# Will this change to a Trainium2 kernel pass its check?

The kernel runs 3 model parts in a row (lintf, moonenc, read2) on the 8 cores of one Trainium2 chip. It is written with Tile and Bass and kept as a source tree under src/, which a build step joins into one file. The check builds it, runs it in the instruction-level simulator with the race detector on, and compares the outputs with a reference. The source before the change passes.

## The change

~~~diff
--- a/src/moonenc/layer.py
+++ b/src/moonenc/layer.py
@@ -1,6 +1,5 @@
 from src.common import exchange
 from src.moonenc import attend, enter, prepare, tail
-from src.moonenc.config import HEAD
 def tables(k, t):
     prepare.tables(k, t)
 def heads(k, t):
@@ -8,7 +7,7 @@
 def enter_and_share(k, t, l, rows, beside=None):
     with exchange.open_(k, 1, t.got) as cc:
         enter.run(k, t, l, rows, beside)
-        gain = exchange.scatter(cc, 0, t.got[:HEAD], t.out[:], "R e S n t -> S e R n t")
+        gain = exchange.scatter(cc, 0, t.got[:], t.out[:], "R e S n t -> S e R n t")
         exchange.arrived(cc, 0, gain, t.got)
 def attend_and_share(k, t, l):
     with exchange.open_(k, 1, t.mixA) as cc:
--- a/src/moonenc/plan.py
+++ b/src/moonenc/plan.py
@@ -17,7 +17,7 @@
         ("out", "live", 4096, (52, 8, 3, 96), BF),
         ("vB", "live", 4608, (52, 768), BF),
         ("gT", "live", 0, (128, 13, 96), BF),
-        ("got", "live", 9216, (128, 8, 3, 96), BF),
+        ("got", "live", 9216, (52, 8, 3, 96), BF),
         ("kB", "live", 13824, (128, 768), BF),
         ("qB", "live", 15360, (128, 768), BF),
         ("V", "live", 16896, (128, 6, 53), BF),
--- a/src/moonenc/prepare.py
+++ b/src/moonenc/prepare.py
@@ -9,10 +9,7 @@
         put.then_inc(k.e0, 1)
         nc.gpsimd.wait_ge(k.e0, 1)
         nc.gpsimd.memset(t.hT[96:, 3, :], 1.0).then_inc(k.e0, 1)
-        nc.gpsimd.wait_ge(k.e0, 2)
-        for rows in (slice(32, 64), slice(64, 128)):
-            nc.gpsimd.memset(t.got[rows, :, 0, :], 0.0).then_inc(k.e0, 1)
-        done[(k.e0, 4)] = [t.tab, t.raw, t.hT, t.got]
+        done[(k.e0, 2)] = [t.tab, t.raw, t.hT]
         whole(done)
 def heads(k, t):
     nc, done = k.nc, {}
--- a/src/moonenc/scores.py
+++ b/src/moonenc/scores.py
@@ -3,10 +3,10 @@
 from src.moonenc.config import HALF, HEAD, MAX_ROW
 ROWS = PSUM["moon.rows"]
 def order_queries(k, t):
-    k.nc.vector.tensor_copy(t.qB[:HEAD].rearrange("p (r t) -> p r t", r=8), t.got[:HEAD, :, 1, :]).then_inc(k.e0, 1)
+    k.nc.vector.tensor_copy(t.qB[:HEAD].rearrange("p (r t) -> p r t", r=8), t.got[:, :, 1, :]).then_inc(k.e0, 1)
 def order(k, t):
     for dst, n in ((t.kB, 0), (t.vB, 2)):
-        k.nc.gpsimd.tensor_copy(dst[:HEAD].rearrange("p (r t) -> p r t", r=8), t.got[:HEAD, :, n, :]).then_inc(k.e1, 1)
+        k.nc.gpsimd.tensor_copy(dst[:HEAD].rearrange("p (r t) -> p r t", r=8), t.got[:, :, n, :]).then_inc(k.e1, 1)
 def multiply(k, t, i):
     k.nc.tensor.wait_ge(k.e0, 1)
     if i >= 2:
@@ -14,7 +14,7 @@
     warm.inline(k, 2 * (i % 2), 1)
     for c in range(2):
         out = k.banks[2 * (i % 2) + c][:, 128 * (1 - c):128 * (1 - c) + HALF].rearrange("p (r t) -> p r t", r=4)
-        put = k.nc.tensor.matmul(out, t.qB[:, 128 * i:128 * i + 128], t.got[:, 4 * c:4 * c + 4, 0, :], start=True, stop=True)
+        put = k.nc.tensor.matmul(out, t.qB[:HEAD, 128 * i:128 * i + 128], t.got[:, 4 * c:4 * c + 4, 0, :], start=True, stop=True)
     put.then_inc(k.score, 1)
 def maximum(k, t, i):
     k.nc.vector.wait_ge(k.score, i + 1)
--- a/src/schedule.py
+++ b/src/schedule.py
@@ -30,12 +30,12 @@
     lintf.fold_up(k, lt)
     lintf.project_and_share(k, lt)
     warm.run(k, 4, 10)
+    moonenc.tables(k, mt)
     up, dn = moonenc_plan.mlp_loads(mt, ins, 0)[:2], moonenc_plan.mlp_loads(mt, ins, 0)[2:]
     n = weights.run("load_moon0", n, up, pace=1)
     n = weights.run("load_table2", n, dn + tables[2:4], pace=2)
     lintf.expand_and_share(k, lt)
     table.run(k, rt, 2)
-    moonenc.tables(k, mt)
     lintf.finish(k, lt)
     n = weights.run("load_table4", n, tables[4:], pace=3)
     moonenc.enter_and_share(k, mt, 0, lt.y0[0], lintf.second_half(k, lt, mt.x))
~~~

## Review

The change moves moonenc.tables ahead of the load_moon0 loads in src/schedule.py. The question: what is the full order of calls in src/schedule.py around that move?

~~~text
$ cat -n src/schedule.py | sed -n '1,75p'
1	from src.common import constants, core, norms, stream, warm
2	from src.lintf import layer as lintf
3	from src.lintf import plan as lintf_plan
4	from src.moonenc import layer as moonenc
5	from src.moonenc import plan as moonenc_plan
6	from src.read2 import layer as read2
7	from src.read2 import plan as read2_plan
8	from src.read2 import table
9	def run(tc, ins, outs):
10	    k = core.Core(tc)
11	    k.const, k.norm = constants.place(k), norms.place(k)
12	    lt, mt, rt = lintf_plan.place(k), moonenc_plan.place(k), read2_plan.place(k)
13	    with tc.manual_schedule():
14	        program(k, lt, mt, rt, ins, outs)
15	    k.close()
16	def program(k, lt, mt, rt, ins, outs):
17	    weights = stream.Stream(k)
18	    tables = read2_plan.table_loads(rt, ins)
19	    weights.vectors("load_vectors", constants.early_loads(k.const, ins))
20	    n = weights.run("load_first", 0, lintf_plan.first_loads(lt, ins), queues=2)
21	    pid = k.nc.sync.partition_id()
22	    norms.prepare(k)
23	    constants.prepare(k)
24	    n = weights.run("load_lintf", n, lintf_plan.later_loads(lt, ins) + moonenc_plan.qkvo_loads(mt, ins, 0))
25	    small = lintf_plan.own_loads(lt, ins, pid) + constants.late_loads(k.const, ins) + moonenc_plan.angle_loads(mt, ins, pid)
26	    n = weights.run("load_small", n, small)
27	    lintf.attend_and_share(k, lt)
28	    warm.run(k, 3, 5)
29	    constants.turn_late(k)
30	    lintf.fold_up(k, lt)
31	    lintf.project_and_share(k, lt)
32	    warm.run(k, 4, 10)
33	    up, dn = moonenc_plan.mlp_loads(mt, ins, 0)[:2], moonenc_plan.mlp_loads(mt, ins, 0)[2:]
34	    n = weights.run("load_moon0", n, up, pace=1)
35	    n = weights.run("load_table2", n, dn + tables[2:4], pace=2)
36	    lintf.expand_and_share(k, lt)
37	    table.run(k, rt, 2)
38	    moonenc.tables(k, mt)
39	    lintf.finish(k, lt)
40	    n = weights.run("load_table4", n, tables[4:], pace=3)
41	    moonenc.enter_and_share(k, mt, 0, lt.y0[0], lintf.second_half(k, lt, mt.x))
42	    moonenc.heads(k, mt)
43	    y0 = lintf.keep_rows(k, lt)
44	    table.run(k, rt, 3)
45	    warm.run(k, 4, 5)
46	    moonenc.attend_and_share(k, mt, 0)
47	    warm.run(k, 4, 18)
48	    moonenc.finish(k, mt, 0)
49	    n = weights.run("load_moon1", n, moonenc_plan.loads(mt, ins, 1) + tables[:2], pace=4)
50	    moonenc.enter_and_share(k, mt, 1, mt.x)
51	    table.run(k, rt, 4)
52	    warm.run(k, 4, 5)
53	    moonenc.attend_and_share(k, mt, 1)
54	    table.run(k, rt, 5)
55	    warm.run(k, 4, 4)
56	    moonenc.finish(k, mt, 1)
57	    n = weights.run("load_read", n, read2_plan.mlp_loads(rt, ins), pace=5)
58	    read2.fold(k, rt)
59	    read2.enter_and_share(k, rt, mt.x)
60	    read2.clear(k, rt)
61	    moonenc.round_rows(k, mt)
62	    table.run(k, rt, 0)
63	    read2.gate_and_share(k, rt)
64	    table.run(k, rt, 1)
65	    read2.sum_and_share(k, rt)
66	    warm.run(k, 4, 16)
67	    halves = [(y0[:, 512 * c:512 * c + 512], outs[0][:, 512 * c:512 * c + 512]) for c in range(2)]
68	    read2.read_and_share(k, rt, halves, (mt.y1[:], outs[1]))
69	    warm.run(k, 2, 26)
70	    read2.finish(k, rt, outs[2])
~~~

src/schedule.py puts moonenc.tables at line 38, after table.run at line 37 and lintf.expand_and_share at line 36; the change moves it between warm.run at line 32 and the loads at lines 33 to 35. The question: which tiles lie where in src/moonenc/plan.py, and which share bytes?

~~~text
$ cat -n src/moonenc/plan.py | sed -n '1,80p'
1	import concourse.bass as bass
2	from src.common.core import BF, F32
3	from src.moonenc.config import KP
4	def place(k):
5	    rows = [(f"w_{n}{l}", "moon", 3328 * j, (KP, 4, 416), BF) for j, n in enumerate("qkv") for l in range(2)]
6	    rows += [(f"w_o{l}", "moon", 9984, (52, 8, 416), BF) for l in range(2)]
7	    for l in range(2):
8	        at = 16640 + 24960 * l
9	        rows += [
10	            (f"w_up{l}", "moon", at, (KP + 1, 4, 1664), BF),
11	            (f"w_dn{l}", "moon", at + 13312, (128, 13, 416), BF),
12	            (f"b_dn{l}", "moon", at + 24128, (1, 416), BF),
13	        ]
14	    return k.arena.place_all("moon", rows + [
15	        ("pT", "live", 0, (128, 2, 6, 384), BF),
16	        ("turn", "live", 0, (96, 4, 8, 16, 2), F32),
17	        ("out", "live", 4096, (52, 8, 3, 96), BF),
18	        ("vB", "live", 4608, (52, 768), BF),
19	        ("gT", "live", 0, (128, 13, 96), BF),
20	        ("got", "live", 9216, (128, 8, 3, 96), BF),
21	        ("kB", "live", 13824, (128, 768), BF),
22	        ("qB", "live", 15360, (128, 768), BF),
23	        ("V", "live", 16896, (128, 6, 53), BF),
24	        ("mix", "live", 17536, (128, 6, 52), BF),
25	        ("mixT", "live", 18176, (52, 8, 96), BF),
26	        ("hd_k", "live", 17952, (96, 8, 52), BF),
27	        ("hd_q", "live", 18784, (96, 8, 52), BF),
28	        ("mixA", "live", 19712, (52, 8, 96), BF),
29	        ("h", "live", 21248, (96, 416), BF),
30	        ("hT", "live", 22080, (128, 4, 96), BF),
31	        ("x", "live", 22848, (96, 416), F32),
32	        ("nm", "live", 24512, (128, 6), BF),
33	        ("inv", "live", 24544, (128, 6), F32),
34	        ("tab", "live", 24576, (96, 2, 16, 2), F32),
35	        ("raw", "live", 24832, (96, 2, 16), BF),
36	        ("y1", "live", 21248, (96, 416), BF),
37	    ])
38	def weight(t, name, l):
39	    return getattr(t, f"{name}{l}")
40	def loads(t, ins, l):
41	    return qkvo_loads(t, ins, l) + mlp_loads(t, ins, l)
42	def qkvo_loads(t, ins, l):
43	    out = []
44	    for n in "kqv":
45	        w = weight(t, f"w_{n}", l)
46	        out.append((w, w[:], ins[f"moonenc_w_{n}"][l].rearrange("(p k) n -> p k n", p=KP)))
47	    w = weight(t, "w_o", l)
48	    return out + [(w, w[:], ins["moonenc_w_o"][l].rearrange("(h e) n -> e h n", h=8))]
49	def mlp_loads(t, ins, l):
50	    up, dn, bd = (weight(t, n, l) for n in ("w_up", "w_dn", "b_dn"))
51	    return [
52	        (up, up[:KP], ins["moonenc_w_up"][l].rearrange("(p k) n -> p k n", p=KP)),
53	        (up, up[KP:, 3, :], ins["moonenc_b_up"][l].rearrange("(o n) -> o n", o=1)),
54	        (dn, dn[:], ins["moonenc_w_down"][l].rearrange("(k p) n -> p k n", p=128)),
55	        (bd, bd[:], ins["moonenc_b_down"][l].rearrange("(o n) -> o n", o=1)),
56	    ]
57	def angle_loads(t, ins, pid):
58	    return [(t.raw, t.raw[16 * i:16 * i + 16, j, :], ins[n][bass.ds(pid * 16 + 128 * i, 16), :])
59	            for j, n in enumerate(("moonenc_cos", "moonenc_sin")) for i in range(6)]
~~~

The question: which instructions does tables in src/moonenc/prepare.py issue, on which engines, and which waits stand in it?

~~~text
$ cat -n src/moonenc/prepare.py | sed -n '1,60p'
1	from src.common.core import whole
2	from src.moonenc.config import HEAD, KP, MAX_ROW
3	def tables(k, t):
4	    nc, done = k.nc, {}
5	    with k.tc.tile_critical(name="moon_tables", done=done):
6	        for j in range(2):
7	            for e in range(2):
8	                put = nc.gpsimd.tensor_copy(t.tab[:, j, :, e], t.raw[:, j, :])
9	        put.then_inc(k.e0, 1)
10	        nc.gpsimd.wait_ge(k.e0, 1)
11	        nc.gpsimd.memset(t.hT[96:, 3, :], 1.0).then_inc(k.e0, 1)
12	        nc.gpsimd.wait_ge(k.e0, 2)
13	        for rows in (slice(32, 64), slice(64, 128)):
14	            nc.gpsimd.memset(t.got[rows, :, 0, :], 0.0).then_inc(k.e0, 1)
15	        done[(k.e0, 4)] = [t.tab, t.raw, t.hT, t.got]
16	        whole(done)
17	def heads(k, t):
18	    nc, done = k.nc, {}
19	    with k.tc.tile_critical(name="moon_heads", done=done):
20	        nc.gpsimd.memset(t.V[:, :, HEAD:HEAD + 1], 1.0).then_inc(k.e0, 1)
21	        nc.gpsimd.wait_ge(k.e0, 1)
22	        for rows in (t.qB, t.kB):
23	            nc.gpsimd.memset(rows[32:64, :], 0.0).then_inc(k.e0, 1)
24	            nc.gpsimd.wait_ge(k.e0, 2 if rows is t.qB else 4)
25	            nc.gpsimd.memset(rows[64:, :], 0.0).then_inc(k.e0, 1)
26	        nc.gpsimd.wait_ge(k.e0, 5)
27	        nc.gpsimd.memset(t.kB[MAX_ROW:MAX_ROW + 1, :], 1.0).then_inc(k.e0, 1)
28	        done[(k.e0, 6)] = [t.V, t.kB, t.qB]
29	        whole(done)
30	assert KP >= 96
~~~

src/moonenc/plan.py puts hT at 22080, tab at 24576, raw at 24832 and got at 9216 of the region live; tables in src/moonenc/prepare.py reads raw and writes tab, hT and got with gpsimd, and counts k.e0. The question: which tiles of src/lintf/plan.py lie over those bytes?

~~~text
$ cat -n src/lintf/plan.py | sed -n '1,70p'
1	import concourse.bass as bass
2	from src.common.core import BF, F32
3	def place(k):
4	    t = k.arena.place_all("lintf", [
5	        *((f"x{i}", "table", 2048 * i, (128, 1024), BF) for i in range(6)),
6	        ("hT", "table", 12288, (128, 8, 768), BF),
7	        ("w_qkv", "table", 24576, (128, 3, 8, 128), BF),
8	        ("h", "table", 30720, (128, 3, 1024), BF),
9	        ("elu", "table", 36864, (128, 4, 384), F32),
10	        ("w_g", "table", 43008, (128, 3, 8, 128), BF),
11	        ("b_v2", "table", 49664, (1, 128), BF),
12	        ("w_o", "flip", 0, (128, 8, 1024), BF),
13	        ("w_up", "flip", 16384, (128, 8, 512), BF),
14	        ("b_up", "flip", 54272, (128, 4), F32),
15	        ("w_dn", "flip", 24576, (128, 4, 1024), BF),
16	        *((f"h2A{c}", "flip", 32768 + 3072 * c, (128, 8, 2, 96), BF) for c in range(4)),
17	        ("hidT", "flip", 45056, (128, 4, 6, 128), BF),
18	        ("qT", "flip", 51200, (128, 768), BF),
19	        ("kT", "flip", 52736, (128, 768), BF),
20	        ("part", "flip", 0, (96, 8, 1024), BF),
21	        ("sT", "live", 0, (128, 2, 2688), BF),
22	        *((f"yp{i}", "live", 2048 * i, (128, 1024), BF) for i in range(6)),
23	        ("va", "live", 12288, (128, 6, 2, 65), BF),
24	        ("mix", "live", 13856, (128, 6, 128), BF),
25	        ("mixT", "mail", 0, (128, 8, 6, 16), BF),
26	        ("mixA", "mail", 1856, (128, 8, 96), BF),
27	        ("res", "live", 13856, (96, 1024), F32),
28	        *((f"h2T{c}", "mail", 384 * c, (128, 2, 96), BF) for c in range(4)),
29	        ("xr", "live", 21152, (96, 1024), BF),
30	        ("h2", "live", 19616, (96, 1024), BF),
31	        *((f"y0_{c}", "flip", 16384 + 1024 * c, (96, 512), BF) for c in range(2)),
32	    ])
33	    t.x = [getattr(t, f"x{i}") for i in range(6)]
34	    t.y0 = [t.y0_0, t.y0_1]
35	    t.h2A, t.h2T = [t.h2A0, t.h2A1, t.h2A2, t.h2A3], [t.h2T0, t.h2T1, t.h2T2, t.h2T3]
36	    t.yp = [getattr(t, f"yp{i}") for i in range(6)]
37	    return t
38	def first_loads(t, ins):
39	    x = ins["lintf_x"]
40	    loads = [(t.x[i], t.x[i][:], x[128 * i:128 * i + 128, :]) for i in range(6)]
41	    qkv = [(t.w_qkv, t.w_qkv[:, j], ins["lintf_" + n].rearrange("(p k) n -> p k n", p=128)) for j, n in enumerate(("w_q", "w_k", "w_v"))]
42	    return loads + qkv
43	def later_loads(t, ins):
44	    loads = []
45	    for w, n, order, parts in ((t.w_o, "w_o", "(k p)", 4), (t.w_up, "w_mup", "(p k)", 2), (t.w_dn, "w_mdown", "(k p)", 2)):
46	        src = ins["lintf_" + n].rearrange(f"{order} n -> p k n", p=128)
47	        step = src.shape[1] // parts
48	        loads += [(w, w[:, c * step:(c + 1) * step, :], src[:, c * step:(c + 1) * step, :]) for c in range(parts)]
49	    return loads
50	def own_loads(t, ins, pid):
51	    return [(t.xr, t.xr[16 * i:16 * i + 16, :], ins["lintf_x"][bass.ds(pid * 16 + 128 * i, 16), :]) for i in range(6)]
~~~

The change also drops the rows of got beyond 52 in src/moonenc/plan.py and restricts the qB operand to HEAD rows in src/moonenc/scores.py. The question: which rows of qB, kB and got are read and written in src/moonenc/scores.py, and on which engines?

~~~text
$ cat -n src/moonenc/scores.py | sed -n '1,80p'
1	from src.common.arena import PSUM
2	from src.common import flips, softmax, warm
3	from src.moonenc.config import HALF, HEAD, MAX_ROW
4	ROWS = PSUM["moon.rows"]
5	def order_queries(k, t):
6	    k.nc.vector.tensor_copy(t.qB[:HEAD].rearrange("p (r t) -> p r t", r=8), t.got[:HEAD, :, 1, :]).then_inc(k.e0, 1)
7	def order(k, t):
8	    for dst, n in ((t.kB, 0), (t.vB, 2)):
9	        k.nc.gpsimd.tensor_copy(dst[:HEAD].rearrange("p (r t) -> p r t", r=8), t.got[:HEAD, :, n, :]).then_inc(k.e1, 1)
10	def multiply(k, t, i):
11	    k.nc.tensor.wait_ge(k.e0, 1)
12	    if i >= 2:
13	        k.nc.tensor.wait_ge(k.score_d, i - 1)
14	    warm.inline(k, 2 * (i % 2), 1)
15	    for c in range(2):
16	        out = k.banks[2 * (i % 2) + c][:, 128 * (1 - c):128 * (1 - c) + HALF].rearrange("p (r t) -> p r t", r=4)
17	        put = k.nc.tensor.matmul(out, t.qB[:, 128 * i:128 * i + 128], t.got[:, 4 * c:4 * c + 4, 0, :], start=True, stop=True)
18	    put.then_inc(k.score, 1)
19	def maximum(k, t, i):
20	    k.nc.vector.wait_ge(k.score, i + 1)
21	    softmax.lowest(k, t.nm[:, i:i + 1], k.pairs[PSUM["moon.scores"][i % 2]][:, 128:896]).then_inc(k.score_d, 1)
22	def flip(k, t, c):
23	    k.nc.tensor.wait_ge(k.score_d, 3 * c + 3)
24	    if c:
25	        k.nc.tensor.wait_ge(k.flip_a, 2)
26	    for j in range(3):
27	        i = 3 * c + j
28	        put = k.nc.tensor.transpose(k.half(ROWS)[MAX_ROW:MAX_ROW + 1, 128 * j:128 * j + 128], t.nm[:, i:i + 1], k.const.ident[:])
29	    put.then_inc(k.flip, 1)
30	def keep(k, t, c):
31	    engine, event = ((k.nc.scalar, k.flip_a), (k.nc.vector, k.flip_d))[c]
32	    row = slice(MAX_ROW, MAX_ROW + 1)
33	    engine.wait_ge(k.flip, 2 + c)
34	    flips.copy_out(engine, t.qB[row, HALF * c:HALF * c + HALF], k.half(ROWS)[row, :HALF]).then_inc(event, 1)
~~~

Hazard one: with the plans, xr (live 21152 to 23200, 96 rows) lies over hT (22080 to 22848). The order of blocks is known from src/schedule.py, but the bodies are not. The question: which tiles do project_and_share and expand_and_share use in src/lintf/layer.py?

~~~text
$ cat -n src/lintf/layer.py | sed -n '1,75p'
1	from src.common import exchange
2	from src.common.core import BF, whole
3	from src.lintf import attend, fold, mlp, outproj
4	from src.lintf import finish as last
5	def attend_and_share(k, t):
6	    with exchange.open_(k, 1, t.mixA) as cc:
7	        attend.run(k, t)
8	        gain = exchange.scatter(cc, 0, t.mixA[:], t.mixT[:].rearrange("p s i a -> p s (i a)"), "R p S t -> S p R t")
9	        exchange.arrived(cc, 0, gain, t.mixA)
10	def fold_up(k, t):
11	    done = {}
12	    with k.tc.tile_critical(name="lintf_fold", done=done):
13	        fold.up(k, t)
14	        fold.up_uses(k, t, done)
15	        whole(done)
16	def project_and_share(k, t):
17	    with exchange.open_(k, 5, *t.h2A) as cc:
18	        outproj.run(k, t)
19	        gains = {c: exchange.gather(cc, c, t.h2A[c][:], t.h2T[c][:], "R p k t -> S p R k t", sent=4) for c in mlp.ORDER}
20	        for c in mlp.ORDER:
21	            exchange.arrived(cc, c, gains[c], t.h2A[c])
22	        exchange.left(k, cc, 4, 4, *t.h2T)
23	def expand_and_share(k, t):
24	    with exchange.open_(k, 2, t.part) as cc:
25	        mlp.run(k, t)
26	        gain = 0
27	        for i in range(6):
28	            gain += exchange.scatter(cc, 0, t.part[16 * i:16 * i + 16], t.yp[i][:], "R (S a) n -> S a R n", sent=1)
29	        exchange.arrived(cc, 0, gain, t.part)
30	        exchange.left(k, cc, 1, 6, *t.yp)
31	def finish(k, t):
32	    last.first(k, t)
33	def second_half(k, t, x):
34	    return last.Second(k, t, x)
35	def keep_rows(k, t):
36	    rows = k.nc.dram_tensor("y0_mine", [96, 1024], BF)
37	    for c in range(2):
38	        k.nc.sync.dma_start(out=rows[:, 512 * c:512 * c + 512], in_=t.y0[c][:])
39	    return rows
~~~

Hazard two: remote writes into got (live 9216 to 13824) over yp and va once the memset of got is gone. The question: what do open_, scatter and arrived in src/common/exchange.py wait on?

~~~text
$ cat -n src/common/exchange.py | sed -n '1,80p'
1	from concourse import mybir
2	from concourse.replica_groups import get_cc_xor_peer_info
3	CORES = [list(range(8))]
4	BITS = mybir.dt.uint16
5	def open_(k, sems, *buffers):
6	    return k.tc.collective(replica_groups=CORES, shared_outs=[b[:] for b in buffers], sems=sems)
7	def gather(cc, n, into, source, pattern, sent=None):
8	    return cc.remote_dma_broadcast_einops(into, source, remote_sem=cc.sems[n], repeat=pattern, local_sem=cc.sems[sent] if sent else None)
9	def scatter(cc, n, into, source, pattern, sent=None):
10	    return cc.remote_dma_broadcast_einops(into, source, remote_sem=cc.sems[n], rearrange=pattern, local_sem=cc.sems[sent] if sent else None)
11	def to_first(k, cc, n, into, source):
12	    peers = {}
13	    for arm in k.tc.SwitchCoreId([mybir.EngineType.Pool]):
14	        rank = arm.logical % 8
15	        for r in range(8):
16	            peers[r] = get_cc_xor_peer_info(arm.logical - rank + r, r, node_id_4=arm.node_id_4)
17	        mine = peers[rank]
18	        cc.remote_dma(into[:, rank].bitcast(BITS), source[:].bitcast(BITS), remote_sem=cc.sems[n], pid=mine.peer_pid, routing_id=mine.peer_routing_id,
19	                      dma_engine_mask=mine.peer_dma_mask)
20	        if rank == 0:
21	            cc.wait_inc(cc.sems[n], sum(p.peer_dma_mask.bit_count() for p in peers.values()), acquire=[into[:]])
22	def arrived(cc, n, gain, *buffers):
23	    cc.wait_inc(cc.sems[n], gain, acquire=[b[:] for b in buffers])
24	def left(k, cc, n, sends, *sources):
25	    cc.wait_inc(cc.sems[n], sends * k.nc.gpsimd.remote_dma_broadcast_local_sem_inc, acquire_for_writing=[s[:] for s in sources],
26	                block_collective=True)
27	def release(cc, n, *buffers):
28	    return cc.remote_sem_update_broadcast(cc.sems[n], release=[b[:] for b in buffers]).ins.remote_sem_inc()
29	def credited(cc, n, gain):
30	    cc.wait_inc(cc.sems[n], gain, block_collective=True)
31	def rows_in_pieces(k, cc, first, slot, pieces, other, room):
32	    views = [view(slot, source) for source, _ in pieces]
33	    arrived(cc, first, gather(cc, first, views[0], pieces[0][0], "R p n -> S R p n"), slot)
34	    beside = view(room, other[0])
35	    arrived(cc, first + 1, gather(cc, first + 1, beside, other[0], "R p n -> S R p n"), room)
36	    store_rows(k, views[0], pieces[0][1])
37	    credit = release(cc, first + 2, slot)
38	    store_rows(k, beside, other[1])
39	    credited(cc, first + 2, credit)
40	    arrived(cc, first + 3, gather(cc, first + 3, views[1], pieces[1][0], "R p n -> S R p n"), slot)
41	    store_rows(k, views[1], pieces[1][1])
42	def view(slot, source):
43	    rows, width = source.shape
44	    return slot.rearrange("r n -> (r n)")[:8 * rows * width].rearrange("(r p n) -> r p n", r=8, p=rows)
45	def store_rows(k, every, out):
46	    rows = out.rearrange("(i r a) n -> i r a n", i=6, r=8)
47	    for i in range(6):
48	        k.nc.sync.dma_start(out=rows[i], in_=every[:, 16 * i:16 * i + 16, :])
~~~

The lines show tables waiting on gpsimd, and exchange.open_ handing the guard of got to tc.collective; tables now comes ahead of load_moon0. The question: which docs lines tell how critical blocks reuse semaphores?

~~~text
$ grep -rnE 'tile_critical|collective\(|block_collective|clobber_nop|shared_outs' docs
(library or docs, not printed)
~~~

The move of tables changes which blocks stand around it in the use of k.pace. The question: which lines of src use e0 or pace, and what are HEAD and MAX_ROW?

~~~text
$ grep -rnE 'k\.(e0|pace)\b|HEAD =|MAX_ROW =|HEAD, |KP =|KP,.*=' src
src/common/warm.py:11:        inline(k, bank, count).then_inc(k.e0, 1)
src/common/warm.py:12:        done[(k.e0, 1)] = [k.const.ident, k.banks[bank]]
src/common/stream.py:19:                k.nc.sync.wait_ge(k.pace, pace)
src/moonenc/config.py:4:KT, KP = 4, 104
src/moonenc/config.py:5:HEADS, HEAD = 8, 52
src/moonenc/config.py:9:MAX_ROW = 64
src/moonenc/weigh.py:4:from src.moonenc.config import HALF, HEAD, SCALE, TILES
src/moonenc/weigh.py:9:        put = k.nc.tensor.transpose(k.half(V_BANK)[:, HEAD * j:HEAD * j + HEAD], t.vB[:, 128 * j:128 * j + 128], k.const.ident[:HEAD, :HEAD])
src/moonenc/weigh.py:40:        put = k.nc.tensor.transpose(k.half(FLIP_BANKS[c])[:HEAD, 128 * j:128 * j + 128], t.mix[:, 3 * c + j, :], k.const.ident[:])
src/moonenc/weigh.py:45:    k.nc.scalar.copy(dst, k.half(FLIP_BANKS[c])[:HEAD, :HALF]).then_inc(k.flip_a, 1)
src/moonenc/enter.py:6:from src.moonenc.config import HEAD, HEADS, KP, KT, OWN, TURN, WIDTH
src/moonenc/enter.py:18:        put = product(k, k.banks[V_BANKS[g]][:HEAD, OWN * j:OWN * j + OWN], steps)
src/moonenc/enter.py:22:    src = k.banks[V_BANKS[g]][:HEAD, :4 * OWN].rearrange("p (h t) -> p h t", h=4)
src/moonenc/enter.py:50:    src = k.half(FLIP_BANKS[n])[:HEAD, :HEADS * OWN].rearrange("p (h t) -> p h t", h=HEADS)
src/moonenc/outproj.py:9:    nc.tensor.nop().then_inc(k.pace, 1)
src/moonenc/scores.py:3:from src.moonenc.config import HALF, HEAD, MAX_ROW
src/moonenc/scores.py:6:    k.nc.vector.tensor_copy(t.qB[:HEAD].rearrange("p (r t) -> p r t", r=8), t.got[:HEAD, :, 1, :]).then_inc(k.e0, 1)
src/moonenc/scores.py:9:        k.nc.gpsimd.tensor_copy(dst[:HEAD].rearrange("p (r t) -> p r t", r=8), t.got[:HEAD, :, n, :]).then_inc(k.e1, 1)
src/moonenc/scores.py:11:    k.nc.tensor.wait_ge(k.e0, 1)
src/moonenc/prepare.py:2:from src.moonenc.config import HEAD, KP, MAX_ROW
src/moonenc/prepare.py:9:        put.then_inc(k.e0, 1)
src/moonenc/prepare.py:10:        nc.gpsimd.wait_ge(k.e0, 1)
src/moonenc/prepare.py:11:        nc.gpsimd.memset(t.hT[96:, 3, :], 1.0).then_inc(k.e0, 1)
src/moonenc/prepare.py:12:        nc.gpsimd.wait_ge(k.e0, 2)
src/moonenc/prepare.py:14:            nc.gpsimd.memset(t.got[rows, :, 0, :], 0.0).then_inc(k.e0, 1)
src/moonenc/prepare.py:15:        done[(k.e0, 4)] = [t.tab, t.raw, t.hT, t.got]
src/moonenc/prepare.py:20:        nc.gpsimd.memset(t.V[:, :, HEAD:HEAD + 1], 1.0).then_inc(k.e0, 1)
src/moonenc/prepare.py:21:        nc.gpsimd.wait_ge(k.e0, 1)
src/moonenc/prepare.py:23:            nc.gpsimd.memset(rows[32:64, :], 0.0).then_inc(k.e0, 1)
src/moonenc/prepare.py:24:            nc.gpsimd.wait_ge(k.e0, 2 if rows is t.qB else 4)
src/moonenc/prepare.py:25:            nc.gpsimd.memset(rows[64:, :], 0.0).then_inc(k.e0, 1)
src/moonenc/prepare.py:26:        nc.gpsimd.wait_ge(k.e0, 5)
src/moonenc/prepare.py:27:        nc.gpsimd.memset(t.kB[MAX_ROW:MAX_ROW + 1, :], 1.0).then_inc(k.e0, 1)
src/moonenc/prepare.py:28:        done[(k.e0, 6)] = [t.V, t.kB, t.qB]
src/moonenc/attend.py:55:    done[(k.e0, 1)] = [t.got, t.qB]
src/read2/readout.py:44:    softmax.weights(k, t.alpha[:, c:c + 1], t.neg[:, c - 1:c], -1.0, t.neg[:, c:c + 1]).then_inc(k.e0, 1)
src/read2/readout.py:80:        nc.vector.wait_ge(k.e0, c)
src/read2/readout.py:151:    done[(k.e0, 3)] = []
src/read2/merge.py:9:        k.nc.gpsimd.memset(t.oA[:], 0.0).then_inc(k.e0, 1)
src/read2/merge.py:10:        k.nc.gpsimd.wait_ge(k.e0, 1)
(68 lines in all)
~~~

src/moonenc/config.py gives HEAD 52 and MAX_ROW 64, so row 64 of qB is outside the narrowed operand. The docs grep points to programming-models/02-tile.md lines 118 to 180. The question: what do these lines say on done and reuse of a semaphore?

~~~text
$ cat -n docs/trainium-docs/programming-models/02-tile.md | sed -n '112,184p'
(library or docs, not printed)
~~~

The moved block now stands on gpsimd between project_and_share and expand_and_share. The question: which tiles, semaphores and engines does src/lintf/outproj.py use?

~~~text
$ cat -n src/lintf/outproj.py | sed -n '10,62p'
10	        steps = [(t.mixA[:, r, :], t.w_o[:, r, cols]) for r in range(8)]
11	        product(k, k.banks[BANKS[c]][:OWN, :], [*steps, row_of_ones(k, OWN, k.const.b_o[:, cols])]).then_inc(k.mm, 1)
12	        if c == 0:
13	            k.nc.tensor.nop().then_inc(k.pace, 1)
14	def residual(k, t):
15	    for c in range(2):
16	        cols = slice(512 * c, 512 * c + 512)
17	        k.nc.vector.wait_ge(k.mm, c + 1)
18	        k.nc.vector.tensor_tensor(t.res[:, cols], k.banks[BANKS[c]][:OWN, :], t.xr[:, cols], op=Alu.add).then_inc(k.mm_d, 1)
19	        k.nc.vector.drain()
20	        norms.piece(k, 0, c, t.res[:, cols], OWN)
21	def normalize(k, t):
22	    nc, n = k.nc, k.norm
23	    norms.gather(k, 0, 2, OWN, EPS)
24	    norms.shift(k, 0, OWN)
25	    norms.scale(k, 0, t.h2[:, :512], t.res[:, :512], OWN, nc.scalar)
26	    nc.vector.drain()
27	    nc.vector.tensor_scalar(t.h2[:, 512:], t.res[:, 512:], n.root[:OWN, 0:1], n.shift[:OWN, 0:1],
28	                            op0=Alu.mult, op1=Alu.add).then_inc(k.e0, 1)
29	def flip(k, t):
30	    nc = k.nc
31	    nc.tensor.wait_ge(k.scaled, 1)
32	    nc.tensor.wait_ge(k.e0, 1)
33	    for g in range(2):
34	        flips.flip(k, FLIP_BANKS[g], [t.h2[:, n::KT] for n in range(4 * g, 4 * g + 4)], OWN).then_inc(k.flip, 1)
35	def keep(k, t):
36	    for c in range(4):
37	        engine, event = ((k.nc.scalar, k.flip_a), (k.nc.vector, k.flip_d))[c // 2]
38	        engine.wait_ge(k.flip, 1 + c // 2)
39	        src = k.half(FLIP_BANKS[c // 2])[:, 2 * OWN * (c % 2):2 * OWN * (c % 2) + 2 * OWN].rearrange("p (n t) -> p n t", n=2)
40	        flips.copy_out(engine, t.h2T[c][:], src).then_inc(event, 1)
41	def run(k, t):
42	    done, c, b = {}, k.const, k.banks
43	    with k.tc.tile_critical(name="lintf_project", done=done):
44	        touch(k.nc.scalar, t.h2, *t.h2T[:2])
45	        touch(k.nc.vector, t.res, t.h2, *t.h2T[2:])
46	        touch(k.nc.gpsimd, k.norm.root)
47	        multiply(k, t)
48	        residual(k, t)
49	        normalize(k, t)
50	        warm.inline(k, 4, 10)
51	        flip(k, t)
52	        keep(k, t)
53	        norms.finish(k, done, 1, t.res)
54	        done[(k.mm, 2)] = [t.mixA, t.w_o, c.ones, c.b_o, b[0], b[1]]
55	        done[(k.mm_d, 2)] = [t.xr, t.res, b[0], b[1]]
56	        done[(k.e0, 1)] = [t.res, t.h2, k.norm.root, k.norm.shift]
57	        done[(k.flip, 2)] = [t.h2, c.ident, b[2], b[3], b[4]]
58	        done[(k.flip_a, 1)], done[(k.flip_a, 2)] = [t.h2T[0]], [t.h2T[1], b[2]]
59	        done[(k.flip_d, 1)], done[(k.flip_d, 2)] = [t.h2T[2]], [t.h2T[3], b[3]]
60	        whole(done)
~~~

outproj lists xr at k.mm_d. A reader of rows 52 to 127 of got could remain. The question: which lines in the whole of src name got?

~~~text
$ grep -rnE '\bgot\b' src
src/moonenc/layer.py:9:    with exchange.open_(k, 1, t.got) as cc:
src/moonenc/layer.py:11:        gain = exchange.scatter(cc, 0, t.got[:HEAD], t.out[:], "R e S n t -> S e R n t")
src/moonenc/layer.py:12:        exchange.arrived(cc, 0, gain, t.got)
src/moonenc/plan.py:20:        ("got", "live", 9216, (128, 8, 3, 96), BF),
src/moonenc/scores.py:6:    k.nc.vector.tensor_copy(t.qB[:HEAD].rearrange("p (r t) -> p r t", r=8), t.got[:HEAD, :, 1, :]).then_inc(k.e0, 1)
src/moonenc/scores.py:9:        k.nc.gpsimd.tensor_copy(dst[:HEAD].rearrange("p (r t) -> p r t", r=8), t.got[:HEAD, :, n, :]).then_inc(k.e1, 1)
src/moonenc/scores.py:17:        put = k.nc.tensor.matmul(out, t.qB[:, 128 * i:128 * i + 128], t.got[:, 4 * c:4 * c + 4, 0, :], start=True, stop=True)
src/moonenc/prepare.py:14:            nc.gpsimd.memset(t.got[rows, :, 0, :], 0.0).then_inc(k.e0, 1)
src/moonenc/prepare.py:15:        done[(k.e0, 4)] = [t.tab, t.raw, t.hT, t.got]
src/moonenc/attend.py:55:    done[(k.e0, 1)] = [t.got, t.qB]
src/moonenc/attend.py:56:    done[(k.e1, 2)] = [t.got, t.kB, t.vB]
src/moonenc/attend.py:57:    done[(k.score, 6)] = [t.got, t.qB, b[0], b[2]]
~~~

The list of got over src shows one reader of rows past 52, scores.py line 17, and the change narrows it.

## Verdict

1. The change cuts got to 52 rows, drops its memsets, narrows the score operand from 128 to HEAD = 52 rows (config.py line 5), and moves tables ahead of load_moon0.
2. Rows: the grep for got shows scores.py line 17 as the one full-row reader; prepare.py line 14 zeroed slot 0 there. With K = 52 the same products remain. Row 64 of qB is outside the operand.
3. hT (live 22080 to 22848) overlaps xr (21152 to 23200). The memset takes rows 96 up, xr has 96 rows, and outproj.py line 55 lists xr at mm_d 2. lintf places no other live tile over hT's last slot, tab or raw.
4. e0: tables adds 2, as its new done says. The e0 section before it is warm at schedule.py line 32. raw comes in load_small without pace, so no cycle was found.
5. Weightiest: peers write got over yp, va and sT. The memset stood between, on rows 32 to 127 of slot 0 only. layer.py line 30 waits for the yp sends, and shared_outs names got. The collective's own code was not read, so this is likely, not proven, safe.

Forecast: passes.

## The check

~~~text
tile_stack_lintf_moonenc_read2.py: 46 modules, 1915 lines
Relative error of output 0 in the simulator: 3.289e-03
Relative error of output 1 in the simulator: 3.937e-03
Relative error of output 2 in the simulator: 1.011e-02
1 passed
~~~

## What the pass rests on

The changed kernel passed the check without the memset. With the memset gone, peers' writes into got must follow the sends from yp, for which layer.py line 30 waits. lib/concourse/tile.py line 727 defines wait_inc; the question: what do block_collective and acquire_for_writing make wait?

~~~text
$ cat -n lib/concourse/tile.py | sed -n '727,806p'
(library or docs, not printed)
~~~

lib/concourse/tile.py defines remote_dma_broadcast_einops at line 952. The question: what guards the source of a send with local_sem, and one without it?

~~~text
$ cat -n lib/concourse/tile.py | sed -n '952,1030p'
(library or docs, not printed)
~~~

The row bound has no second guard in the lines read. The question: what does the check report when the score matmul reads rows 52 to 127 of got, which nothing clears?

The change drops the memsets that zeroed slot 0 of got on rows 32 to 127, and passed with got of 52 rows and a score matmul of 52 rows. The patch restores the 128-row got and operand, without the memsets. Rows 52 to 127 of got then have no writer: the scatter fills 52 rows. At live 9216 to 13824 lie yp4 (8192 to 10240), yp5 (10240 to 12288) and va (12288 to 13848), each of 128 rows. The matmul should read bytes last written through those tiles.

~~~diff
--- a/src/moonenc/layer.py
+++ b/src/moonenc/layer.py
@@ -7,7 +7,7 @@
 def enter_and_share(k, t, l, rows, beside=None):
     with exchange.open_(k, 1, t.got) as cc:
         enter.run(k, t, l, rows, beside)
-        gain = exchange.scatter(cc, 0, t.got[:], t.out[:], "R e S n t -> S e R n t")
+        gain = exchange.scatter(cc, 0, t.got[:52], t.out[:], "R e S n t -> S e R n t")
         exchange.arrived(cc, 0, gain, t.got)
 def attend_and_share(k, t, l):
     with exchange.open_(k, 1, t.mixA) as cc:
--- a/src/moonenc/plan.py
+++ b/src/moonenc/plan.py
@@ -17,7 +17,7 @@
         ("out", "live", 4096, (52, 8, 3, 96), BF),
         ("vB", "live", 4608, (52, 768), BF),
         ("gT", "live", 0, (128, 13, 96), BF),
-        ("got", "live", 9216, (52, 8, 3, 96), BF),
+        ("got", "live", 9216, (128, 8, 3, 96), BF),
         ("kB", "live", 13824, (128, 768), BF),
         ("qB", "live", 15360, (128, 768), BF),
         ("V", "live", 16896, (128, 6, 53), BF),
--- a/src/moonenc/scores.py
+++ b/src/moonenc/scores.py
@@ -3,10 +3,10 @@
 from src.moonenc.config import HALF, HEAD, MAX_ROW
 ROWS = PSUM["moon.rows"]
 def order_queries(k, t):
-    k.nc.vector.tensor_copy(t.qB[:HEAD].rearrange("p (r t) -> p r t", r=8), t.got[:, :, 1, :]).then_inc(k.e0, 1)
+    k.nc.vector.tensor_copy(t.qB[:HEAD].rearrange("p (r t) -> p r t", r=8), t.got[:HEAD, :, 1, :]).then_inc(k.e0, 1)
 def order(k, t):
     for dst, n in ((t.kB, 0), (t.vB, 2)):
-        k.nc.gpsimd.tensor_copy(dst[:HEAD].rearrange("p (r t) -> p r t", r=8), t.got[:, :, n, :]).then_inc(k.e1, 1)
+        k.nc.gpsimd.tensor_copy(dst[:HEAD].rearrange("p (r t) -> p r t", r=8), t.got[:HEAD, :, n, :]).then_inc(k.e1, 1)
 def multiply(k, t, i):
     k.nc.tensor.wait_ge(k.e0, 1)
     if i >= 2:
@@ -14,7 +14,7 @@
     warm.inline(k, 2 * (i % 2), 1)
     for c in range(2):
         out = k.banks[2 * (i % 2) + c][:, 128 * (1 - c):128 * (1 - c) + HALF].rearrange("p (r t) -> p r t", r=4)
-        put = k.nc.tensor.matmul(out, t.qB[:HEAD, 128 * i:128 * i + 128], t.got[:, 4 * c:4 * c + 4, 0, :], start=True, stop=True)
+        put = k.nc.tensor.matmul(out, t.qB[:, 128 * i:128 * i + 128], t.got[:, 4 * c:4 * c + 4, 0, :], start=True, stop=True)
     put.then_inc(k.score, 1)
 def maximum(k, t, i):
     k.nc.vector.wait_ge(k.score, i + 1)
~~~

The build likely succeeds, and the simulator likely stops at the score matmul of src/moonenc/scores.py, reporting that its read of moon_got potentially conflicts with lintf_yp4, lintf_yp5 or lintf_va.

~~~text
tile_stack_lintf_moonenc_read2.py: 46 modules, 1915 lines
E   concourse.bass_interp.WorkerFailure: Worker process crashed during simulation: 1 (exit code 1), 2 (exit code 1), 3 (exit code 1), 4 (exit code 1), 5 (exit code 1), 6 (exit code 1), 7 (exit code 1), 8 (exit code 1)
E   Worker 1 raised RuntimeError: Attempt to read data for sbuf tensor timed_kernel/moon_got_175 (id: 88) accessed memory that's potentially conflicting with
E     - timed_kernel/lintf_yp4_141 (debug: Some(OpDebugInfo(OpDebugInfoData { op_name: None, tensorizer_id: None, filename: Some("tile_stack_lintf_moonenc_read2.py"), lineno: Some(50), bass_funcname: Some("common_arena__Arena.place"), kernel_name: Some("test_tile_stack_lintf_moonenc_read2:timed_kernel"), 
E     - timed_kernel/lintf_yp5_142 (debug: Some(OpDebugInfo(OpDebugInfoData { op_name: None, tensorizer_id: None, filename: Some("tile_stack_lintf_moonenc_read2.py"), lineno: Some(50), bass_funcname: Some("common_arena__Arena.place"), kernel_name: Some("test_tile_stack_lintf_moonenc_read2:timed_kernel"), 
E    [len(self.mem_ids) = 154]
E   caused by RuntimeError: in instruction I-1654: OpDebugInfo(OpDebugInfoData { op_name: None, tensorizer_id: None, filename: Some("tile_stack_lintf_moonenc_read2.py"), lineno: Some(926), bass_funcname: Some("moonenc_scores__multiply"), kernel_name: Some("test_tile_stack_lintf_moonenc_read2:timed_kernel"), 
E   (The other workers' errors are in this exception's `raised`, and on stderr.)
1 failed
~~~

## Why

The change removes the memsets in src/moonenc/prepare.py that zeroed slot 0 of got on rows 32 to 127. It passes because got has 52 rows in src/moonenc/plan.py and the score matmul in src/moonenc/scores.py takes HEAD = 52 rows, which the scatter fills. The break restored 128 rows in both without the memsets, and worker 1 stopped in moonenc_scores__multiply: its read of moon_got potentially conflicted with lintf_yp4 and lintf_yp5. The runs do not isolate the earlier place of moonenc.tables, its e0 count of 2, or what orders the peers' writes into got after the sends from yp. In these runs the score matmul held where the rows of got it read had been written through got, by scatter or memset, and failed where some had not.

Read before the verdict: src/schedule.py:1-75, src/moonenc/plan.py:1-80, src/moonenc/prepare.py:1-60, src/lintf/plan.py:1-70, src/moonenc/scores.py:1-80, src/lintf/layer.py:1-75, src/common/exchange.py:1-80, docs/trainium-docs/programming-models/02-tile.md:112-184, src/lintf/outproj.py:10-62.
